# Will this change to a Trainium2 kernel pass its check?

The kernel runs 3 model parts in a row (bitnet, griffin, tinyllama) on the 8 cores of one Trainium2 chip. It is written with Tile and Bass and kept as a source tree under src/, which a build step joins into one file. The check builds it, runs it in the instruction-level simulator with the race detector on, and compares the outputs with a reference. The source before the change passes.

## The change

~~~diff
--- a/src/bitnet/inputs.py
+++ b/src/bitnet/inputs.py
@@ -23,6 +23,8 @@
 def turn(k):
     nc, a = k.nc, k.arena
     x, ident = a["b_xtok"], a["c_ident"]
+    nc.gpsimd.memset(a["b_ss"][:], 1.0)
+    squares(k, (0, 1))
     for i0 in range(0, KC, 3):
         n = min(3, KC - i0)
         ps = a.bank("tp", (128, 3, TOKENS), BF16)
@@ -33,16 +35,15 @@
                 )
         for i in range(n):
             dst, g = a["b_xT"][:, i0 + i, :], k.rows.col("b_ga", i0 + i)
-            if i == 1 and i0 > 6:
+            if (i0 + i) % 2:
                 nc.scalar.activation(dst, ps[:, i, :], ACT.Copy, scale=g)
             else:
                 nc.vector.tensor_scalar_mul(dst, ps[:, i, :], g)
-def squares(k):
+def squares(k, tiles):
     nc, a = k.nc, k.arena
-    ss = a["b_ss"]
-    nc.gpsimd.memset(ss[:], 1.0)
-    for t, (_, n) in enumerate(TILES):
-        nc.scalar.activation(a["b_junk"][:n], a["b_xtok"][:n, t, :], ACT.Square, accum_out=ss[:n, t : t + 1])
+    for t in tiles:
+        n = TILES[t][1]
+        nc.scalar.activation(a["b_junk"][:n], a["b_xtok"][:n, t, :], ACT.Square, accum_out=a["b_ss"][:n, t : t + 1])
 def scale(k):
     spread(k, k.arena["b_rb"][:], rstd(k, k.arena["b_ss"][:], D, EPS), TILES)
 def residual(k):
--- a/src/bitnet/mlp.py
+++ b/src/bitnet/mlp.py
@@ -52,7 +52,8 @@
         for m in range(4):
             banks.append(Sums(k, 1 if m == 3 else 2, n))
             k.marks[f"b_gate{c}"] = feed(m, order[:HALF])
-        r3 = scales(k, c, sums)
+            if m == 1:
+                r3 = scales(k, c, sums)
         feed(0, order[HALF:])
         spread(k, a[f"b_r3{c}"][:], r3, [(0, own), (own, own)])
     def group(m):
--- a/src/bitnet/plan.py
+++ b/src/bitnet/plan.py
@@ -34,8 +34,8 @@
         Buf("b_xrr", (128, OWNS), BF16, B_QKV, B_WO),
         Buf("b_wgu", (128, KC, 2, FFC), BF16, B_QKV, B_MLP),
         Buf("b_wgur", (128, KC, 2, 64), BF16, B_WO, B_MLP),
-        Buf("b_wd", (128, 3, D), BF16, B_MLP, B_DOWN),
-        Buf("b_wdr", (128, D), BF16, B_MLP, B_DOWN),
+        Buf("b_wd", (128, 3, D), BF16, B_WO, B_DOWN),
+        Buf("b_wdr", (128, D), BF16, B_WO, B_DOWN),
         Buf("b_gated", (128, 2, 2, CHUNKS[0][1]), F32, B_MLP, B_MLP),
     ]
     for c, (_, n) in enumerate(CHUNKS):
--- a/src/bitnet/proj.py
+++ b/src/bitnet/proj.py
@@ -27,7 +27,8 @@
     feed = lambda j, heads: sums[j].feed(0, [(outs[j][1](i), moving(k, c, landed, i, outs[j][2])) for i in heads])
     for heads in ARRIVALS[:2]:
         for j in range(3):
-            feed(j, heads)
+            last = feed(j, heads)
+    k.marks.setdefault("b_proj", last)
     for m in range(2):
         feed(m, ARRIVALS[2])
         nc.vector.tensor_add(x1[:, m, :], sums[m].ps[:], a["b_xr"][:, m, t0 : t0 + n])
--- a/src/bitnet/rotary.py
+++ b/src/bitnet/rotary.py
@@ -1,6 +1,7 @@
 from concourse import bass
 from src.bitnet.config import CHUNKS, OWN, SCALE, TILES, TOKENS
 from src.common.cores import BF16
+from src.common.mm import chain
 def tables(k):
     nc, a = k.nc, k.arena
     cs = a["b_cs"]
@@ -31,6 +32,7 @@
     t1, t2 = (a["b_turn"][:, k.turns % 2, i, :n] for i in range(2))
     nc.vector.tensor_mul(t1, ps, a["b_cosT"][:, row, :n])
     nc.vector.tensor_mul(t2, ps, a["b_sinT"][:, row, :n])
-    nc.vector.tensor_add(dst[0:64, :], t1[0:64, :], t2[64:128, :])
-    nc.vector.tensor_add(dst[64:128, :], t1[64:128, :], t2[0:64, :])
+    out = a.bank("acc", (128, n))
+    chain(nc, out[:], [(a["c_ident"][:], t1), (a["c_swap"][:], t2)])
+    nc.scalar.copy(dst, out[:])
 
--- a/src/common/consts.py
+++ b/src/common/consts.py
@@ -7,6 +7,7 @@
     return [
         Buf("c_ident", (128, 128), BF16, *ALWAYS),
         Buf("c_ones", (128, 128), BF16, *ALWAYS),
+        Buf("c_swap", (128, 128), BF16, *ALWAYS),
         Buf("c_ones8", (8, 1), F32, *ALWAYS),
         Buf("c_half", (8, 2), F32, *ALWAYS),
     ]
@@ -17,6 +18,8 @@
     nc.gpsimd.affine_select(
         ident[:], ones[:], pattern=[[-1, 128]], compare_op=ALU.is_equal, fill=0.0, base=0, channel_multiplier=1
     )
+    for h in range(2):
+        nc.gpsimd.tensor_copy(a["c_swap"][:, 64 * h : 64 * h + 64], ident[:, 64 - 64 * h : 128 - 64 * h])
     nc.vector.memset(a["c_ones8"][:], 1.0)
     for h in range(2):
         nc.vector.tensor_reduce(out=a["c_half"][:, h : h + 1], in_=ident[:8, h:8:2], op=ALU.add, axis=k.X)
--- a/src/griffin/gates.py
+++ b/src/griffin/gates.py
@@ -28,7 +28,6 @@
         for j, (name, bias) in enumerate((("g_tr", 2), ("g_ti", 4))):
             b = h[:, bias + m : bias + m + 1]
             nc.scalar.activation(a[name][:, m, :], banks[m][j], ACT.Tanh, bias=b, scale=0.5)
-    for m in range(2):
         s, keep = h[:, m : m + 1], a["g_tr"][:, m, :]
         nc.scalar.activation(keep, keep, ACT.Exp, bias=s, scale=s)
     for m in range(2):
--- a/src/griffin/inputs.py
+++ b/src/griffin/inputs.py
@@ -16,7 +16,8 @@
         for m in range(2):
             banks[j, m] = Sums(k, 1, TOKENS)
             feed(j, m, ORDER[:HALF])
-    scale = Rstd(k, rows, D, EPS)
+        if j == 0:
+            scale = Rstd(k, rows, D, EPS)
     feed(0, 0, ORDER[HALF:])
     scale.spread(rs[:])
     nc.gpsimd.memset(a["g_u"][:, :, : TAPS - 1], 0.0)
--- a/src/griffin/mlp.py
+++ b/src/griffin/mlp.py
@@ -20,7 +20,8 @@
         return last
     for m in range(GROUPS):
         feed(m, ORDER[:HALF])
-    scale = Rstd(k, rows, D, EPS)
+        if m == 1:
+            scale = Rstd(k, rows, D, EPS)
     for m in range(GROUPS):
         k.marks[f"g_gate{m}"] = feed(m, ORDER[HALF:])
         if m == 0:
--- a/src/schedule.py
+++ b/src/schedule.py
@@ -51,7 +51,6 @@
             tinyllama_in = griffin(k, griffin_in)
             tinyllama(k, *tinyllama_in)
 def bitnet_attention(k):
-    b_inputs.squares(k)
     k.rows.turn(k, first=True)
     b_inputs.turn(k)
     b_att.masks(k)
@@ -79,6 +78,9 @@
     for c in range(2):
         b_proj.project(k, c, mixes)
         x1.append(b_proj.hand_out(k, c))
+        if c == 0:
+            k.stream.hold(k.marks["b_proj"])
+            b_mlp.load_down(k)
     g_gates.constants(k)
     k.arena.enter(stages.B_MLP)
     for c in range(2):
@@ -97,7 +99,7 @@
     return x
 def load_griffin(k):
     k.stream.hold(k.marks["b_gate0"])
-    for load in (b_mlp.load_down, g_in.load, g_gates.load, g_proj.load, g_mlp.load):
+    for load in (g_in.load, g_gates.load, g_proj.load, g_mlp.load):
         load(k)
 def griffin(k, x):
     u = g_in.branches(k, *x)
~~~

## Review

The diff widens the stage ranges of b_wd and b_wdr in src/bitnet/plan.py from B_MLP to B_WO, so their bytes must be free one stage earlier. Which buffers stand beside them in the plan, and what stage ranges do they carry?

~~~text
$ cat -n src/bitnet/plan.py | sed -n '1,60p'
1	from concourse import bass
2	from src.bitnet.config import CHUNKS, D, DH, FFC, KC, MAIN, MIX, OWN, OWNS, TOKENS
3	from src.common.arena import Buf
4	from src.common.cores import BF16, F32
5	from src.common.stages import B_ATT, B_DOWN, B_MLP, B_QKV, B_WO, G_GATE, G_IN, G_WO
6	def buffers():
7	    out = [
8	        Buf("b_xtok", (128, 3, D), BF16, B_QKV, B_QKV),
9	        Buf("b_junk", (128, D), BF16, B_QKV, B_QKV),
10	        Buf("b_xT", (128, KC, TOKENS), BF16, B_QKV, B_QKV),
11	        Buf("b_ss", (128, 3), F32, B_QKV, B_QKV),
12	        Buf("b_rb", (128, TOKENS), F32, B_QKV, B_QKV),
13	        Buf("b_cs", (128, 3, 4, 64), BF16, B_QKV, B_QKV),
14	        Buf("b_cosT", (128, 3, TOKENS), F32, B_QKV, B_QKV),
15	        Buf("b_sinT", (128, 3, TOKENS), F32, B_QKV, B_QKV),
16	        Buf("b_turn", (128, 2, 2, TOKENS), BF16, B_QKV, B_QKV),
17	        Buf("b_wkv", (128, KC, 2, DH), BF16, B_QKV, B_QKV),
18	        Buf("b_wq", (128, KC, 3 * DH), BF16, B_QKV, B_QKV),
19	        Buf("b_vT", (128, TOKENS), BF16, B_QKV, B_QKV),
20	        Buf("b_kT", (128, 2, TOKENS), BF16, B_QKV, B_WO),
21	        Buf("b_v", (128, 2, 3 * DH), BF16, B_QKV, B_WO),
22	        Buf("b_qT", (128, 2, TOKENS), BF16, B_QKV, B_ATT),
23	        Buf("b_qsT", (128, OWNS), BF16, B_QKV, B_ATT),
24	        Buf("b_mask", (128, 128 + TOKENS), BF16, B_QKV, B_ATT),
25	        Buf("b_p", (128, 4, TOKENS), BF16, B_ATT, B_ATT),
26	        Buf("b_pT", (128, 3, 3, 128), BF16, B_ATT, B_ATT),
27	        Buf("b_sm", (128, 3, 8), F32, B_ATT, B_ATT),
28	        Buf("b_mix", (128, MIX), BF16, B_ATT, B_MLP),
29	        Buf("b_wom", (128, KC, MAIN), BF16, B_QKV, B_WO),
30	        Buf("b_wor", (128, KC, 128), BF16, B_QKV, B_WO),
31	        Buf("b_xrtok", (128, 3, MAIN), BF16, B_QKV, B_WO),
32	        Buf("b_xrrtok", (128, 2, 128), BF16, B_QKV, B_WO),
33	        Buf("b_xr", (128, 2, TOKENS), BF16, B_QKV, B_WO),
34	        Buf("b_xrr", (128, OWNS), BF16, B_QKV, B_WO),
35	        Buf("b_wgu", (128, KC, 2, FFC), BF16, B_QKV, B_MLP),
36	        Buf("b_wgur", (128, KC, 2, 64), BF16, B_WO, B_MLP),
37	        Buf("b_wd", (128, 3, D), BF16, B_MLP, B_DOWN),
38	        Buf("b_wdr", (128, D), BF16, B_MLP, B_DOWN),
39	        Buf("b_gated", (128, 2, 2, CHUNKS[0][1]), F32, B_MLP, B_MLP),
40	    ]
41	    for c, (_, n) in enumerate(CHUNKS):
42	        own, c = OWN[c], str(c)
43	        out += [
44	            Buf("b_x1" + c, (128, 2, n), F32, B_WO, G_IN),
45	            Buf("b_x1r" + c, (128, own), F32, B_WO, G_IN),
46	            Buf("b_sq" + c, (128, 2, n), BF16, B_WO, B_MLP),
47	            Buf("b_sqr" + c, (128, own), BF16, B_WO, B_MLP),
48	            Buf("b_xg0" + c, (128, n), BF16, B_WO, B_DOWN),
49	            Buf("b_xg1" + c, (128, n), BF16, B_WO, B_DOWN),
50	            Buf("b_xgr" + c, (128, own), BF16, B_WO, B_DOWN),
51	            Buf("b_st" + c, (1, n + own), F32, B_WO, B_DOWN),
52	            Buf("b_r3" + c, (128, n), F32, B_MLP, B_MLP),
53	            Buf("b_hid" + c, (128, 3, n), BF16, B_MLP, B_DOWN),
54	            Buf("b_hidr" + c, (128, n), BF16, B_WO, B_DOWN),
55	            Buf("b_part" + c, (128, 16 * n + 8 * own), BF16, B_DOWN, G_GATE),
56	            Buf("b_y" + c, (128, 2, n), BF16, G_IN, G_WO),
57	            Buf("b_yr" + c, (128, own), BF16, G_IN, G_IN),
58	            Buf("b_ytok" + c, (own, 2, MAIN), BF16, G_IN, G_WO),
59	            Buf("b_yrtok" + c, (own, 128), BF16, G_IN, G_WO),
60	        ]
~~~

Besides b_wd and b_wdr, the plan keeps b_wom, b_wor, b_wgu, b_xr, b_kT and b_v live at B_WO; b_turn is BF16. Following the schedule hunks: in what order do enter, hold, loads and marks run around attention, projection and load_griffin in src/schedule.py?

~~~text
$ cat -n src/schedule.py | sed -n '22,101p'
22	from src.griffin import proj as g_proj
23	from src.tinyllama import attention as t_att
24	from src.tinyllama import cache as t_cache
25	from src.tinyllama import output as t_out
26	from src.tinyllama import plan as t_plan
27	from src.tinyllama import qkv as t_qkv
28	from src.tinyllama import rotary as t_rot
29	ENGINE = mybir.EngineType
30	ORDERED = {ENGINE.PE, ENGINE.Activation, ENGINE.DVE, ENGINE.Pool, ENGINE.SP}
31	def buffers(rows):
32	    own = consts.buffers() + rows.buffers() + landing.buffers() + norms.buffers()
33	    return own + b_plan.buffers() + g_plan.buffers() + t_plan.buffers()
34	def vectors():
35	    rows = Rows()
36	    for add in (b_plan.rows, g_plan.rows, t_plan.rows):
37	        add(rows)
38	    return rows
39	def run(k):
40	    with k.tc.manual_schedule(engines=ORDERED):
41	        k.rows.load_rows(k, first=True)
42	        b_inputs.load(k)
43	        b_inputs.load_tables(k)
44	        k.cores = Cores(k.nc)
45	        b_qkv.load(k)
46	        b_proj.load(k)
47	        consts.make(k)
48	        with Exchange(k, k.landing.aps() + b_plan.landings(k) + k.outputs.aps()) as k.exchange:
49	            mixes = bitnet_attention(k)
50	            griffin_in = bitnet_mlp(k, mixes)
51	            tinyllama_in = griffin(k, griffin_in)
52	            tinyllama(k, *tinyllama_in)
53	def bitnet_attention(k):
54	    b_inputs.squares(k)
55	    k.rows.turn(k, first=True)
56	    b_inputs.turn(k)
57	    b_att.masks(k)
58	    k.rows.load_rows(k)
59	    b_inputs.load_residual(k)
60	    kv = b_qkv.kv(k)
61	    b_inputs.scale(k)
62	    b_rot.tables(k)
63	    b_mlp.load(k)
64	    q0 = b_qkv.q(k, 0)
65	    b_qkv.trade(k, kv)
66	    b_rot.query_tables(k)
67	    b_qkv.turn_q(k, 0, q0)
68	    for head in (1, SHARED):
69	        b_qkv.turn_q(k, head, b_qkv.q(k, head))
70	    k.arena.enter(stages.B_ATT)
71	    mixes = b_att.attention(k)
72	    k.arena.enter(stages.B_WO)
73	    k.rows.turn(k)
74	    b_inputs.residual(k)
75	    return mixes
76	def bitnet_mlp(k, mixes):
77	    b_mlp.pair_up(k)
78	    x1, y = [], {}
79	    for c in range(2):
80	        b_proj.project(k, c, mixes)
81	        x1.append(b_proj.hand_out(k, c))
82	    g_gates.constants(k)
83	    k.arena.enter(stages.B_MLP)
84	    for c in range(2):
85	        weave(b_mlp.gate_up(k, c, *x1[c]), (1, [lambda: load_griffin(k)] if c == 0 else []))
86	    k.arena.enter(stages.B_DOWN)
87	    for c in range(2):
88	        y[c] = b_mlp.down(k, c)
89	    t_rot.matrices(k)
90	    t_rot.mask(k)
91	    k.arena.enter(stages.G_IN)
92	    b_mlp.finish(k, 0, y[0])
93	    x = g_hand.hand_over(k)
94	    b_mlp.finish(k, 1, y[1])
95	    for c in range(2):
96	        b_out.output(k, c)
97	    return x
98	def load_griffin(k):
99	    k.stream.hold(k.marks["b_gate0"])
100	    for load in (b_mlp.load_down, g_in.load, g_gates.load, g_proj.load, g_mlp.load):
101	        load(k)
~~~

The plan lists stage ranges without addresses. Starting from the Buf and bank names in the diff: where in src/common are the arena, the bank function, the Sums and chain helpers and hold defined, and who allocates acc banks there?

~~~text
$ grep -rnE '\.bank\(|Sums\(|def |tile_pool|"acc"|class ' src/common
src/common/sums.py:2:def partial(k, dst, groups, terms):
src/common/sums.py:7:        sums = Sums(k, per, n)
src/common/sums.py:11:def scatter(k, landed, part):
src/common/sums.py:14:def added(k, landed):
src/common/sums.py:16:    sums = Sums(k, 1, n)
src/common/mm.py:5:def chain(nc, out, terms):
src/common/mm.py:10:def side_by_side(nc, outs, steps):
src/common/mm.py:15:class Sums:
src/common/mm.py:16:    def __init__(self, k, groups, n):
src/common/mm.py:19:        self.ps = k.arena.bank("acc", (128, groups * n))
src/common/mm.py:20:    def feed(self, group, terms):
src/common/mm.py:28:    def __getitem__(self, group):
src/common/mm.py:30:def evacuate(k, dst, ps):
src/common/landing.py:8:def buffers():
src/common/landing.py:11:class Landing:
src/common/landing.py:12:    def __init__(self, k):
src/common/landing.py:14:    def aps(self):
src/common/landing.py:16:    def data(self, name, width, at=0):
src/common/landing.py:18:    def sums(self, name, width):
src/common/cores.py:5:class Cores:
src/common/cores.py:6:    def __init__(self, nc):
src/common/outputs.py:3:class Outputs:
src/common/outputs.py:4:    def __init__(self, k, count):
src/common/outputs.py:8:    def aps(self):
src/common/outputs.py:10:    def turn(self, dst, y):
src/common/outputs.py:13:        ps = a.bank("tp", (tile, tiles, 256), BF16)
src/common/outputs.py:21:    def moves(self, i, tok, t0):
src/common/outputs.py:28:    def store(self, i):
src/common/arena.py:7:class Buf:
src/common/arena.py:14:    def bytes(self):
src/common/arena.py:24:def place(bufs, limit=SBUF_BYTES):
src/common/arena.py:29:def _place(bufs, order):
src/common/arena.py:41:class Arena:
src/common/arena.py:42:    def __init__(self, sbuf, psum, bufs):
src/common/arena.py:48:    def enter(self, stage):
src/common/arena.py:51:    def __getitem__(self, name):
src/common/arena.py:57:    def bank(self, tag, shape, dtype=mybir.dt.float32):
src/common/stream.py:4:class Stream:
src/common/stream.py:5:    def __init__(self, k):
src/common/stream.py:7:    def hold(self, until):
(88 lines in all)
~~~

The schedule hunk of the diff puts load_down after project and hand_out of chunk 0, in the loop of lines 79 to 81, while the stage is B_WO; the grep shows acc banks behind Sums at mm.py:19. Hazards to decide: squares for tiles 0 and 1 only, down weights over live bytes, acc slots taken while held, changed accumulation and engine order. How many entries has TILES, imported by inputs.py and rotary.py from config?

~~~text
$ cat -n src/bitnet/config.py | sed -n '1,40p'
1	D = 2560
2	KC = D // 128
3	DH = 128
4	HPP = 5
5	SHARED = 2
6	GROUPS = 4
7	TOKENS = 320
8	CHUNKS = ((0, 256), (256, 64))
9	OWN = (128, 32)
10	OWNS = sum(OWN)
11	TILES = ((0, 128), (128, 128), (256, 64))
12	MIX = 2 * TOKENS + OWNS
13	MAIN = 256
14	REM0 = 2048
15	FF = 3456
16	FFC = FF // 8
17	SCALE = 0.088388348
18	EPS = 1e-06
19	TAIL = 16 * CHUNKS[0][1] + 8 * OWN[0]
~~~

The grep pointed to src/common/arena.py with place, enter and bank at lines 24 to 57. How are addresses assigned from stage ranges, and what does access check?

~~~text
$ cat -n src/common/arena.py | sed -n '1,70p'
1	from dataclasses import dataclass
2	from concourse import mybir
3	SBUF_BYTES = 203 * 1024
4	ALIGN = 32
5	SIZE = {mybir.dt.bfloat16: 2, mybir.dt.float32: 4, mybir.dt.int32: 4}
6	@dataclass(frozen=True)
7	class Buf:
8	    name: str
9	    shape: tuple
10	    dtype: object
11	    first: int
12	    last: int
13	    @property
14	    def bytes(self):
15	        n = SIZE[self.dtype]
16	        for s in self.shape[1:]:
17	            n *= s
18	        return -(-n // ALIGN) * ALIGN
19	ORDERS = (
20	    lambda b: (-b.bytes, b.first, b.name),
21	    lambda b: (-b.bytes * (b.last - b.first + 1), b.name),
22	    lambda b: (-min(b.last - b.first, 8), -b.bytes, b.name),
23	)
24	def place(bufs, limit=SBUF_BYTES):
25	    plans = [_place(bufs, order) for order in ORDERS]
26	    end, offsets = min(plans, key=lambda p: p[0])
27	    assert end <= limit, f"SBUF plan: ends at {end} bytes, limit {limit}"
28	    return offsets
29	def _place(bufs, order):
30	    done, offsets = [], {}
31	    for b in sorted(bufs, key=order):
32	        taken = sorted((o, o + c.bytes) for c, o in done if c.first <= b.last and b.first <= c.last)
33	        at = 0
34	        for lo, hi in taken:
35	            if at + b.bytes <= lo:
36	                break
37	            at = max(at, hi)
38	        done.append((b, at))
39	        offsets[b.name] = at
40	    return max(o + b.bytes for b, o in done), offsets
41	class Arena:
42	    def __init__(self, sbuf, psum, bufs):
43	        self.sbuf, self.psum = sbuf, psum
44	        self.bufs = {b.name: b for b in bufs}
45	        assert len(self.bufs) == len(bufs), "two buffers share a name"
46	        self.offsets = place(bufs)
47	        self.tiles, self.stage = {}, 0
48	    def enter(self, stage):
49	        assert stage > self.stage
50	        self.stage = stage
51	    def __getitem__(self, name):
52	        b = self.bufs[name]
53	        assert b.first <= self.stage <= b.last, f"{name}: stages {b.first} to {b.last}, used in {self.stage}"
54	        if name not in self.tiles:
55	            self.tiles[name] = self.sbuf.tile(list(b.shape), b.dtype, name=name, offset=self.offsets[name])
56	        return self.tiles[name]
57	    def bank(self, tag, shape, dtype=mybir.dt.float32):
58	        return self.psum[tag].tile(list(shape), dtype, name=f"ps_{tag}", tag=tag)
~~~

TILES at config.py:11 has three entries and the third covers tokens 256 to 319, while the diff calls squares with (0, 1); arena.py places buffers by stage overlap and asserts the stage. Does any line of src fill column 2 of b_ss, who else calls squares or load_down, and who uses b_wd, b_turn and the acc tag?

~~~text
$ grep -rnE 'b_ss|squares|load_down|b_wdr?"|b_turn|psum|"acc"|"b_proj"|Rstd\(|b_junk' src
src/main.py:12:BANKS = {"acc": 5, "tp": 2, "misc": 1}
src/main.py:30:        psum = {t: stack.enter_context(tc.psum_pool(name="banks_" + t, bufs=n)) for t, n in BANKS.items()}
src/main.py:32:        k.arena = Arena(sbuf, psum, buffers(k.rows))
src/griffin/inputs.py:19:    scale = Rstd(k, rows, D, EPS)
src/griffin/mlp.py:10:def load_down(k):
src/griffin/mlp.py:23:    scale = Rstd(k, rows, D, EPS)
src/schedule.py:54:    b_inputs.squares(k)
src/schedule.py:100:    for load in (b_mlp.load_down, g_in.load, g_gates.load, g_proj.load, g_mlp.load):
src/schedule.py:115:    for load in (g_mlp.load_down, t_cache.load_weights, t_cache.load_values):
src/common/mm.py:19:        self.ps = k.arena.bank("acc", (128, groups * n))
src/common/arena.py:42:    def __init__(self, sbuf, psum, bufs):
src/common/arena.py:43:        self.sbuf, self.psum = sbuf, psum
src/common/arena.py:58:        return self.psum[tag].tile(list(shape), dtype, name=f"ps_{tag}", tag=tag)
src/common/norms.py:12:def own_sums(k, row, squares):
src/common/norms.py:15:    for group in squares:
src/tinyllama/output.py:12:        ps = a.bank("acc", (128, SEQS))
src/tinyllama/attention.py:7:    banks = [a.bank("acc", (128, OWN * BLOCKS // 2, GROUPS)) for _ in range(2)]
src/tinyllama/attention.py:45:    out = a.bank("acc", (128, COLS))
src/tinyllama/attention.py:66:    out = a.bank("acc", (128, OWN, 2, GROUPS))
src/tinyllama/qkv.py:22:    scale = Rstd(k, sums, D, EPS)
src/tinyllama/qkv.py:26:        ps = a.bank("acc", (128, SEQS))
src/tinyllama/qkv.py:35:    ps = a.bank("acc", (64, OWN))
src/tinyllama/qkv.py:41:    ps = a.bank("acc", (128, GROUPS, OWN))
src/bitnet/inputs.py:40:def squares(k):
src/bitnet/inputs.py:42:    ss = a["b_ss"]
src/bitnet/inputs.py:45:        nc.scalar.activation(a["b_junk"][:n], a["b_xtok"][:n, t, :], ACT.Square, accum_out=ss[:n, t : t + 1])
src/bitnet/inputs.py:47:    spread(k, k.arena["b_rb"][:], rstd(k, k.arena["b_ss"][:], D, EPS), TILES)
src/bitnet/mlp.py:12:def load_down(k):
src/bitnet/mlp.py:14:    k.nc.gpsimd.memset(a["b_wdr"][:], 0.0)
src/bitnet/mlp.py:16:        k.stream.load(a["b_wd"][:, m, :], w[m * 128 : (m + 1) * 128, :])
src/bitnet/mlp.py:17:    k.stream.load(a["b_wdr"][16:64, :], w[384:FFC, :])
src/bitnet/mlp.py:74:    hid, hidr, w, wr, part = a[f"b_hid{c}"], a[f"b_hidr{c}"], a["b_wd"], a["b_wdr"], a[f"b_part{c}"]
src/bitnet/plan.py:9:        Buf("b_junk", (128, D), BF16, B_QKV, B_QKV),
src/bitnet/plan.py:11:        Buf("b_ss", (128, 3), F32, B_QKV, B_QKV),
src/bitnet/plan.py:16:        Buf("b_turn", (128, 2, 2, TOKENS), BF16, B_QKV, B_QKV),
src/bitnet/plan.py:37:        Buf("b_wd", (128, 3, D), BF16, B_MLP, B_DOWN),
src/bitnet/plan.py:38:        Buf("b_wdr", (128, D), BF16, B_MLP, B_DOWN),
src/bitnet/attention.py:44:        self.ps = k.arena.bank("acc", (128, TOKENS))[: self.rows, : self.n]
src/bitnet/attention.py:70:        out = a.bank("acc", (128, 128))[:, : self.rows]
src/bitnet/rotary.py:31:    t1, t2 = (a["b_turn"][:, k.turns % 2, i, :n] for i in range(2))
(42 lines in all)
~~~

Around the first hunk of src/bitnet/inputs.py: how are the rows of b_xtok loaded per tile, and does scale hand all three columns of b_ss to rstd?

~~~text
$ cat -n src/bitnet/inputs.py | sed -n '1,65p'
1	from concourse import bass
2	from src.bitnet.config import CHUNKS, D, EPS, KC, MAIN, OWN, OWNS, REM0, TILES, TOKENS
3	from src.common.cores import BF16
4	from src.common.layout import own_columns
5	from src.common.mm import ACT
6	from src.common.norms import rstd, spread
7	def load(k):
8	    for t, (t0, n) in enumerate(TILES):
9	        k.stream.load(k.arena["b_xtok"][:n, t, :], k.ins["bitnet_x"][t0 : t0 + n, :], packet=2 * D)
10	def load_tables(k):
11	    for at, name in ((0, "cos"), (2, "sin")):
12	        src, dst = k.ins["bitnet_" + name], k.arena["b_cs"]
13	        k.stream.load(dst[:, :2, at, :], src[:256, :].rearrange("(q t) e -> t q e", t=128))
14	        k.stream.load(dst[:64, 2, at, :], src[256:, :])
15	def load_residual(k):
16	    a, cores, x = k.arena, k.cores, k.ins["bitnet_x"]
17	    main = x[:, bass.ds(cores.rank * MAIN, MAIN)]
18	    for t, (t0, n) in enumerate(TILES):
19	        k.stream.small(a["b_xrtok"][:n, t, :], main[t0 : t0 + n, :])
20	    for c, ((t0, _), own) in enumerate(zip(CHUNKS, OWN)):
21	        rows, cols = bass.ds(cores.half * own + t0, own), bass.ds(cores.pair * 128 + REM0, 128)
22	        k.stream.small(a["b_xrrtok"][:own, c, :], x[rows, cols])
23	def turn(k):
24	    nc, a = k.nc, k.arena
25	    x, ident = a["b_xtok"], a["c_ident"]
26	    for i0 in range(0, KC, 3):
27	        n = min(3, KC - i0)
28	        ps = a.bank("tp", (128, 3, TOKENS), BF16)
29	        for i in range(n):
30	            for t, (t0, m) in enumerate(TILES):
31	                nc.tensor.transpose(
32	                    ps[:, i, t0 : t0 + m], x[:m, t, (i0 + i) * 128 : (i0 + i + 1) * 128], ident[:m, :m]
33	                )
34	        for i in range(n):
35	            dst, g = a["b_xT"][:, i0 + i, :], k.rows.col("b_ga", i0 + i)
36	            if i == 1 and i0 > 6:
37	                nc.scalar.activation(dst, ps[:, i, :], ACT.Copy, scale=g)
38	            else:
39	                nc.vector.tensor_scalar_mul(dst, ps[:, i, :], g)
40	def squares(k):
41	    nc, a = k.nc, k.arena
42	    ss = a["b_ss"]
43	    nc.gpsimd.memset(ss[:], 1.0)
44	    for t, (_, n) in enumerate(TILES):
45	        nc.scalar.activation(a["b_junk"][:n], a["b_xtok"][:n, t, :], ACT.Square, accum_out=ss[:n, t : t + 1])
46	def scale(k):
47	    spread(k, k.arena["b_rb"][:], rstd(k, k.arena["b_ss"][:], D, EPS), TILES)
48	def residual(k):
49	    nc, a = k.nc, k.arena
50	    ident = a["c_ident"]
51	    for m in range(2):
52	        ps = a.bank("tp", (128, TOKENS), BF16)
53	        for t, (t0, n) in enumerate(TILES):
54	            nc.tensor.transpose(ps[:, t0 : t0 + n], own_columns(a["b_xrtok"][:n, t, :], m), ident[:n, :n])
55	        nc.vector.tensor_copy(a["b_xr"][:, m, :], ps[:])
56	    ps = a.bank("tp", (128, OWNS), BF16)
57	    for c, own in enumerate(OWN):
58	        at = c * OWN[0]
59	        nc.tensor.transpose(ps[:, at : at + own], a["b_xrrtok"][:own, c, :], ident[:own, :own])
60	    nc.vector.tensor_copy(a["b_xrr"][:], ps[:])
~~~

With the change no line fills column 2 of b_ss with a sum: inputs.py:45 is the writer of b_ss columns, schedule.py:54 its caller, so column 2 keeps the memset 1.0 and scale still passes all columns. load_down writes b_wd at mlp.py:16 and main.py:12 gives acc five slots. Which acc banks are still held when src/bitnet/qkv.py calls the rotary turn that now takes another?

~~~text
$ cat -n src/bitnet/qkv.py | sed -n '1,75p'
1	from concourse import bass
2	from src.bitnet import rotary
3	from src.bitnet.config import CHUNKS, DH, KC, OWN, OWNS, SHARED, TILES, TOKENS
4	from src.common.cores import BF16
5	from src.common.mm import chain, side_by_side
6	from src.common.layout import in_blocks
7	def load(k):
8	    a, half, pair = k.arena, k.cores.half, k.cores.pair
9	    w = {n: in_blocks(k.ins["bitnet_w_" + n]) for n in "kvq"}
10	    for i in range(0, KC, 10):
11	        for j, name in enumerate("kv"):
12	            k.stream.load(a["b_wkv"][:, i : i + 10, j, :], w[name][:, i : i + 10, bass.ds((pair + half) * DH, DH)])
13	    for i in range(0, KC, 10):
14	        k.stream.load(a["b_wq"][:, i : i + 10, :], w["q"][:, i : i + 10, bass.ds(half * 2 * DH, 3 * DH)], packet=6 * DH)
15	def kv(k):
16	    nc, a = k.nc, k.arena
17	    xT, w = a["b_xT"], a["b_wkv"]
18	    ps = [a.bank("acc", (128, TOKENS)) for _ in range(2)]
19	    side_by_side(
20	        nc, [p[:] for p in ps], [[(w[:, i, j, :], xT[:, i, :]) for j in range(2)] for i in range(KC)]
21	    )
22	    return ps
23	def trade(k, ps):
24	    nc, a = k.nc, k.arena
25	    rotary.turn(k, a["b_kT"][:, 0, :], ps[0][:], 0)
26	    nc.vector.tensor_mul(a["b_vT"][:], ps[1][:], a["b_rb"][:])
27	    v, vs = a["b_v"], a.bank("tp", (128, 3 * DH), BF16)
28	    for t, (t0, n) in enumerate(TILES):
29	        nc.tensor.transpose(vs[:n, t * DH : (t + 1) * DH], a["b_vT"][:, t0 : t0 + n], a["c_ident"][:])
30	    parts = ((128, slice(0, 2 * DH)), (TILES[2][1], slice(2 * DH, 3 * DH)))
31	    for n, cols in parts:
32	        nc.scalar.copy(v[:n, 0, cols], vs[:n, cols])
33	    k.exchange.to_sibling(
34	        (a["b_kT"][:, 1, :], a["b_kT"][:, 0, :]), *((v[:n, 1, cols], v[:n, 0, cols]) for n, cols in parts)
35	    )
36	def q(k, head):
37	    a, half = k.arena, k.cores.half
38	    xT = a["b_xT"]
39	    cols = bass.ds((1 - half) * 2 * DH, DH) if head == SHARED else bass.ds(half * DH + head * DH, DH)
40	    w = a["b_wq"][:, :, cols]
41	    ps = a.bank("acc", (128, OWNS if head == SHARED else TOKENS))
42	    if head != SHARED:
43	        chain(k.nc, ps[:], ((w[:, i, :], xT[:, i, :]) for i in range(KC)))
44	        return ps
45	    for c, ((t0, _), own) in enumerate(zip(CHUNKS, OWN)):
46	        tokens, at = bass.ds(half * own + t0, own), c * OWN[0]
47	        chain(k.nc, ps[:, at : at + own], ((w[:, i, :], xT[:, i, tokens]) for i in range(KC)))
48	    return ps
49	def turn_q(k, head, ps):
50	    a = k.arena
51	    dst = a["b_qsT"][:] if head == SHARED else a["b_qT"][:, head, :]
52	    rotary.turn(k, dst, ps[:], 2 if head == SHARED else 1)
~~~

Column 2 of b_ss stays 1.0, so keys and queries of tokens 256 to 319 get another scale. Following b_qT from the plan and the acc bank at attention.py:44: does the softmax subtract a row maximum, or could larger scores overflow to inf?

~~~text
$ cat -n src/bitnet/attention.py | sed -n '1,80p'
1	import numpy as np
2	from concourse import bass
3	from src.bitnet.config import CHUNKS, DH, OWN, SHARED, TILES, TOKENS
4	from src.common.consts import MASKED
5	from src.common.cores import BF16
6	from src.common.mm import ACT, ALU
7	JOBS = [(h, t) for h in range(2) for t in range(3)] + [(SHARED, c) for c in range(2)]
8	LAG_TURN, LAG_MIX = 2, 3
9	def masks(k):
10	    nc, m = k.nc, k.arena["b_mask"]
11	    nc.gpsimd.memset(m[:, :128], 0.0)
12	    nc.gpsimd.affine_select(
13	        m[:, :128], m[:, :128], pattern=[[-1, 128]], compare_op=ALU.is_ge, fill=MASKED, base=0, channel_multiplier=1
14	    )
15	    table = np.zeros((2, 128, TOKENS), np.float32)
16	    for half in range(2):
17	        for (t0, n), own in zip(CHUNKS, OWN):
18	            seen = np.arange(n)[None, :] <= np.arange(own)[:, None] + half * own
19	            table[half, :own, t0 : t0 + n] = np.where(seen, 0.0, MASKED)
20	    table = nc.inline_tensor(table, name="shared_head_masks")
21	    nc.gpsimd.dma_start(m[:, 128:], table.ap()[bass.ds(k.cores.half, 1)].rearrange("o t s -> (o t) s"))
22	def slot(k, head):
23	    pair, half = k.cores.pair, k.cores.half
24	    local = pair + 2 if head == SHARED else pair + half * 3 + head
25	    return (local // 4 + half) % 2
26	class Tile:
27	    def __init__(self, k, i):
28	        self.k, self.i = k, i
29	        self.head, t = JOBS[i]
30	        a = k.arena
31	        if self.head == SHARED:
32	            (t0, n), self.rows, at = CHUNKS[t], OWN[t], t * OWN[0]
33	            self.n, self.q, self.at = t0 + n, a["b_qsT"][:, at : at + self.rows], 2 * TOKENS + at
34	            self.mask, self.first = a["b_mask"][: self.rows, 128 + t0 : 128 + t0 + n], t0
35	        else:
36	            t0, self.rows = TILES[t]
37	            self.n, self.q, self.at = t0 + self.rows, a["b_qT"][:, self.head, t0 : t0 + self.rows], self.head * TOKENS + t0
38	            self.mask, self.first = a["b_mask"][: self.rows, : self.rows], t0
39	        self.p = a["b_p"][: self.rows, i % 4, : self.n]
40	        self.blocks = [(b, n) for b, (t0, n) in enumerate(TILES) if t0 < self.n]
41	    def scores(self):
42	        k, nc = self.k, self.k.nc
43	        keys = k.arena["b_kT"][:, bass.ds(slot(k, self.head), 1), : self.n].rearrange("p o t -> p (o t)")
44	        self.ps = k.arena.bank("acc", (128, TOKENS))[: self.rows, : self.n]
45	        nc.tensor.matmul(self.ps, lhsT=self.q, rhs=keys, start=True, stop=False)
46	        ident = k.arena["c_ident"][: self.rows, : self.rows]
47	        nc.tensor.matmul(self.ps[:, self.first :], lhsT=ident, rhs=self.mask, start=False, stop=True)
48	    def softmax(self):
49	        nc = self.k.nc
50	        nmx, *self.sums = (self.k.arena["b_sm"][: self.rows, j, self.i : self.i + 1] for j in range(3))
51	        nc.vector.reduce_max(nmx, self.ps, axis=self.k.X, negate=True)
52	        nc.scalar.activation(self.p, self.ps, ACT.Exp, bias=nmx, accum_out=self.sums[0])
53	    def normalize(self):
54	        total, inv = self.sums
55	        self.k.nc.vector.reciprocal(inv, total)
56	        self.k.nc.vector.tensor_scalar_mul(self.p, self.p, inv)
57	    def turn(self):
58	        nc, a = self.k.nc, self.k.arena
59	        ps = a.bank("tp", (128, 3, 128), BF16)
60	        self.pT = a["b_pT"][:, self.i % 3]
61	        for b, n in self.blocks:
62	            t0 = TILES[b][0]
63	            nc.tensor.transpose(ps[:n, b, : self.rows], self.p[:, t0 : t0 + n], a["c_ident"][: self.rows, : self.rows])
64	        for n, bs in ((128, slice(0, min(2, len(self.blocks)))), (TILES[2][1], slice(2, len(self.blocks)))):
65	            if bs.start < bs.stop:
66	                copy = nc.scalar.copy if self.i % 2 else nc.vector.tensor_copy
67	                copy(self.pT[:n, bs, : self.rows], ps[:n, bs, : self.rows])
68	    def mix(self):
69	        k, a, nc = self.k, self.k.arena, self.k.nc
70	        out = a.bank("acc", (128, 128))[:, : self.rows]
71	        v = a["b_v"][:].rearrange("t s (b e) -> t s b e", e=DH)[:, bass.ds(slot(k, self.head), 1)]
72	        for b, n in self.blocks:
73	            lhsT = v[:n, :, b, :].rearrange("t o e -> t (o e)")
74	            nc.tensor.matmul(
75	                out, lhsT=lhsT, rhs=self.pT[:n, b, : self.rows], start=b == 0, stop=b == len(self.blocks) - 1
76	            )
77	        nc.scalar.copy(a["b_mix"][:, self.at : self.at + self.rows], out)
78	def send(k, head):
79	    at, n = (2 * TOKENS, sum(OWN)) if head == SHARED else (head * TOKENS, TOKENS)
80	    landed = k.landing.data("b_mix", 8 * n, 8 * at).rearrange("p (r n) -> p r n", r=8)
~~~

The caller in inputs.py gives b_ss to rstd and its result to spread in the norms file, which the grep showed at src/common/norms.py. What does rstd compute from a column of 1.0, how does spread carry it, and which bank does Rstd take when it is built earlier in the Griffin loops?

~~~text
$ cat -n src/common/norms.py | sed -n '1,75p'
1	from src.common.arena import Buf
2	from src.common.consts import ALWAYS
3	from src.common.cores import BF16, F32
4	from src.common.mm import ALU, chain
5	from src.common.rsqrt import rsqrt
6	TILE = 128
7	def buffers():
8	    return [
9	        Buf("n_cols", (TILE, 4, 4), F32, *ALWAYS),
10	        Buf("n_diag", (TILE, 2, 2, TILE), BF16, *ALWAYS),
11	    ]
12	def own_sums(k, row, squares):
13	    nc = k.nc
14	    ps, at = k.arena.bank("misc", (1, 512)), 0
15	    for group in squares:
16	        m = group[0].shape[-1]
17	        chain(nc, ps[:, at : at + m], [(k.arena["c_ones"][:, 0:1], sq) for sq in group])
18	        at += m
19	    nc.vector.tensor_copy(row, ps[:, :at])
20	def share_sums(k, name, row):
21	    rows = k.landing.sums(name, row.shape[-1])
22	    k.exchange.gather((rows, row, "R p n -> S (R p) n"))
23	    return rows
24	def tiles(n):
25	    count = n if n <= TILE else n // 2
26	    return [(t, count) for t in range(0, n, count)]
27	def rstd(k, sums, width, eps, cube=False):
28	    p, j = sums.shape
29	    mean, r, step = (k.arena["n_cols"][:p, i, :j] for i in range(3))
30	    k.nc.vector.tensor_scalar(mean, sums, 1.0 / width, eps, op0=ALU.mult, op1=ALU.add)
31	    rsqrt(k, r, mean, step)
32	    if cube:
33	        k.nc.vector.tensor_mul(step, r, r)
34	        k.nc.vector.tensor_mul(r, step, r)
35	    return r
36	def spread(k, out, r, spans):
37	    nc, a = k.nc, k.arena
38	    ps = a.bank("misc", (128, 512))
39	    for j, (t0, n) in enumerate(spans):
40	        hi, lo = (a["n_diag"][:n, j % 2, i, :n] for i in range(2))
41	        ident, col = a["c_ident"][:n, :n], r[:n, j : j + 1]
42	        nc.vector.tensor_scalar_mul(hi, ident, col)
43	        nc.vector.scalar_tensor_tensor(lo, ident, col, hi, op0=ALU.mult, op1=ALU.subtract)
44	        for i, part in enumerate((hi, lo)):
45	            nc.tensor.matmul(ps[:, t0 : t0 + n], lhsT=a["c_ones"][:n, :], rhs=part, start=i == 0, stop=i == 1)
46	    end = spans[-1][0] + spans[-1][1]
47	    nc.scalar.copy(out, ps[:, :end])
48	class Rstd:
49	    def __init__(self, k, rows, width, eps):
50	        self.k, self.spans = k, tiles(rows.shape[-1])
51	        ps, ones = k.arena.bank("misc", (TILE, 4)), k.arena["c_ones8"][:]
52	        for j, (t0, n) in enumerate(self.spans):
53	            k.nc.tensor.matmul(ps[:n, j : j + 1], lhsT=rows[:, t0 : t0 + n], rhs=ones, start=True, stop=True)
54	        self.r = rstd(k, ps[: self.spans[0][1], : len(self.spans)], width, eps)
55	    def spread(self, out):
56	        spread(self.k, out, self.r, self.spans)
~~~

qkv.py holds two acc banks from kv and one from q0 when trade's rotary turn takes a fourth of five; attention.py:51-52 subtracts the row maximum, so exp cannot overflow for finite scores. norms.py:30 turns the sum 1.0 into a mean of 1/2560 plus 1e-06, and line 31 calls rsqrt, imported from src/common/rsqrt.py. Does that routine stay finite for such a small mean?

~~~text
$ cat -n src/common/rsqrt.py | sed -n '1,40p'
1	from concourse import mybir
2	from src.common.mm import ALU
3	GUESS = 0x5F3759DF
4	STEPS = 3
5	def rsqrt(k, y, x, t):
6	    nc = k.nc
7	    bits = lambda ap: ap.bitcast(mybir.dt.int32)
8	    nc.vector.tensor_scalar(bits(t), bits(x), 1, None, op0=ALU.logical_shift_right)
9	    nc.vector.tensor_scalar(bits(y), bits(t), -1, GUESS, op0=ALU.mult, op1=ALU.add)
10	    for _ in range(STEPS):
11	        nc.vector.scalar_tensor_tensor(t, y, -0.5, y, op0=ALU.mult, op1=ALU.mult)
12	        nc.vector.tensor_mul(t, t, x)
13	        nc.vector.scalar_tensor_tensor(y, t, 1.5, y, op0=ALU.add, op1=ALU.mult)
~~~

The norms file showed that Rstd takes a misc bank, of which main.py:12 gives one, and reads it with the vector engine. Following the hunk of src/bitnet/mlp.py that calls scales inside the loop, and load_down at line 12: which acc and misc banks are held at m == 1, and where do the loads and the memset of b_wdr go?

~~~text
$ cat -n src/bitnet/mlp.py | sed -n '1,72p'
1	from src.bitnet.config import CHUNKS, D, EPS, FFC, KC, MAIN, OWN, REM0, TAIL
2	from src.common.layout import HALF, ORDER, chunks, in_blocks, in_runs
3	from src.common.mm import ACT, Sums, chain
4	from src.common.norms import rstd, spread
5	from src.common.sums import added, partial, scatter
6	def load(k):
7	    a = k.arena
8	    for j, name in enumerate(("gate", "up")):
9	        w = k.ins["bitnet_w_" + name]
10	        k.stream.load(a["b_wgu"][:, :16, j, :], in_runs(w[:REM0, :], 16), packet=2 * FFC)
11	        k.stream.load(a["b_wgu"][:, 16:, j, :], in_blocks(w[REM0:, :]), packet=2 * FFC)
12	def load_down(k):
13	    a, w = k.arena, k.ins["bitnet_w_down"]
14	    k.nc.gpsimd.memset(a["b_wdr"][:], 0.0)
15	    for m in range(3):
16	        k.stream.load(a["b_wd"][:, m, :], w[m * 128 : (m + 1) * 128, :])
17	    k.stream.load(a["b_wdr"][16:64, :], w[384:FFC, :])
18	def pair_up(k):
19	    for j in range(2):
20	        k.nc.gpsimd.tensor_copy(k.arena["b_wgur"][:, :, j, :], k.arena["b_wgu"][:, :, j, FFC - 64 :])
21	    for c in range(2):
22	        k.nc.gpsimd.memset(k.arena[f"b_hidr{c}"][64:, :], 0.0)
23	def scales(k, c, sums):
24	    n, own, a = CHUNKS[c][1], OWN[c], k.arena
25	    ps = a.bank("misc", (own, 4))
26	    for h in range(2):
27	        terms = [(sums[:, h * own : (h + 1) * own], a["c_ones8"][:]), (sums[:, n:], a["c_half"][:, h : h + 1])]
28	        chain(k.nc, ps[:, h : h + 1], terms)
29	    return rstd(k, ps[:, :2], D, EPS, cube=True)
30	def gated(k, dst, c, turn, gate, up):
31	    nc, a = k.nc, k.arena
32	    p, n = dst.shape
33	    relu, act = (a["b_gated"][:p, turn % 2, j, :n] for j in range(2))
34	    nc.scalar.activation(relu, gate, ACT.Relu)
35	    nc.vector.tensor_mul(act, relu, up)
36	    nc.vector.tensor_mul(relu, relu, a[f"b_r3{c}"][:p])
37	    nc.vector.tensor_mul(dst, act, relu)
38	def gate_up(k, c, landed, sums):
39	    a, n, own = k.arena, CHUNKS[c][1], OWN[c]
40	    w, wr = a["b_wgu"], a["b_wgur"][:].rearrange("p i j n -> p i (j n)")
41	    rest = landed[:, 16 * n :].rearrange("p (j b t) -> p j b t", j=4, b=2)
42	    rhs = chunks(landed, n) + [rest[:, j] for j in range(4)]
43	    order = [*ORDER, *range(16, KC)]
44	    banks = []
45	    def feed(m, part):
46	        if m == 3:
47	            return banks[m].feed(0, [(wr[:, i, :], rhs[i]) for i in part])
48	        for j in range(2):
49	            last = banks[m].feed(j, [(w[:, i, j, m * 128 : (m + 1) * 128], rhs[i]) for i in part])
50	        return last
51	    def first():
52	        for m in range(4):
53	            banks.append(Sums(k, 1 if m == 3 else 2, n))
54	            k.marks[f"b_gate{c}"] = feed(m, order[:HALF])
55	        r3 = scales(k, c, sums)
56	        feed(0, order[HALF:])
57	        spread(k, a[f"b_r3{c}"][:], r3, [(0, own), (own, own)])
58	    def group(m):
59	        if m:
60	            feed(m, order[HALF:])
61	        gated(k, a[f"b_hid{c}"][:, m, :], c, m, banks[m][0], banks[m][1])
62	    def last():
63	        feed(3, order[HALF:])
64	        up = a["b_gated"][64:128, 0, 1, :n]
65	        k.nc.scalar.copy(up, banks[3].ps[64:128, :])
66	        relu, act = a["b_gated"][:64, 0, 0, :n], a["b_gated"][:64, 1, 0, :n]
67	        k.nc.scalar.activation(relu, banks[3].ps[:64, :], ACT.Relu)
68	        k.nc.vector.tensor_mul(act, relu, up)
69	        k.nc.vector.tensor_mul(relu, relu, a[f"b_r3{c}"][:64])
70	        k.nc.vector.tensor_mul(a[f"b_hidr{c}"][:64], act, relu)
71	    return [first] + [lambda m=m: group(m) for m in range(3)] + [last]
72	def down(k, c):
~~~

rsqrt.py:10-13 runs three Newton steps from a bit-level guess, so a mean near 1/2560 gives a finite root. mlp.py:25 takes the misc bank at m == 1, and lines 14 to 17 write the down weights on Pool and the stream. Those lines show no tenants of the early bytes and no holders of acc beyond this function. Does the lost third tile give wrong values?

## Verdict

1. The change moves the squares into turn with tiles (0, 1), and drops schedule.py:54, the caller found by grep. config.py:11 has three TILES; the third holds tokens 256 to 319.
2. Before, inputs.py:44-45 summed the squares of all three. Now column 2 of b_ss keeps the memset 1.0. scale (inputs.py:47) still passes the whole tile; norms.py:30 makes the mean 1/2560 + 1e-06, and spread writes its reciprocal root into b_rb for those tokens. V is multiplied by b_rb at qkv.py:26.
3. rsqrt.py:10-13 stays finite, and attention.py:51-52 subtracts the row maximum, so NaN or inf is unlikely. The memory is written and still allocated, so this is no bad read.
4. Rotary takes an acc bank: kv holds two, q0 one, trade's output is the fourth of five (main.py:12, qkv.py:18, 25, 41). These lines show no cycle.
5. b_wd and b_wdr from B_WO: arena.py:32 separates buffers with overlapping stages, arena.py:53 permits the new call. Who held the bytes earlier, the hold, and the SBUF total were not read; open, weighed as less likely.
6. The earlier scales and Rstd take the single misc bank (mlp.py:25, norms.py:51); their arrival waits were not read in full. The gates, c_swap and b_proj mark hunks are likewise open.
7. The lost third sum weighs most: attention of tokens 256 to 319 is wrongly scaled.

Forecast: wrong values.

## The check

~~~text
tile_stack_bitnet_griffin_tinyllama.py: 41 modules, 1674 lines
Relative error of output 0 in the simulator: 2.643e+01
Relative error of output 1 in the simulator: 6.934e-03
Relative error of output 2 in the simulator: 6.990e-03
E   AssertionError: relative error 2.642888e+01 > 2e-2 in output 0
E   assert 26.4288847728059 < 0.02
1 failed
~~~

## Finding the cause

The run confirms wrong values: output 0 is off by 26.43 against a limit of 0.02, while outputs 1 and 2 stay below 0.007. In the changed tree, is squares called in any place other than turn, and at which line would a call for tile 2 belong?

~~~text
$ grep -rnE 'squares\(|b_ss"|tensor_scalar_mul\(dst' src
src/tinyllama/rotary.py:17:            nc.vector.tensor_scalar_mul(dst, src, cos[rows])
src/bitnet/inputs.py:26:    nc.gpsimd.memset(a["b_ss"][:], 1.0)
src/bitnet/inputs.py:27:    squares(k, (0, 1))
src/bitnet/inputs.py:41:                nc.vector.tensor_scalar_mul(dst, ps[:, i, :], g)
src/bitnet/inputs.py:42:def squares(k, tiles):
src/bitnet/inputs.py:46:        nc.scalar.activation(a["b_junk"][:n], a["b_xtok"][:n, t, :], ACT.Square, accum_out=a["b_ss"][:n, t : t + 1])
src/bitnet/inputs.py:48:    spread(k, k.arena["b_rb"][:], rstd(k, k.arena["b_ss"][:], D, EPS), TILES)
src/bitnet/plan.py:11:        Buf("b_ss", (128, 3), F32, B_QKV, B_QKV),
~~~

No other call exists: the grep shows squares called at inputs.py:27 with (0, 1), and line 46 as the writer of single b_ss columns. A call after the transposes, past line 41, restores the third tile. Does output 0 then fall below the limit?

The message names output 0 with relative error 26.43 against the limit 0.02. In src/bitnet/inputs.py, line 26 sets b_ss to 1.0 and line 27, set by the change, calls squares with tiles (0, 1). The change also removed b_inputs.squares(k) from src/schedule.py, which had covered every entry of TILES. config.py:11 has a third tile, tokens 256 to 319, so column 2 keeps 1.0 instead of the sum of squares. scale at line 48 passes that column to rstd, whose mean becomes 1/2560 + 1e-06; spread writes the wrong reciprocal root to b_rb for those tokens, and qkv.py:26 multiplies V by it. The wrong V likely carries through the projection into output 0. The patch adds the squares of tile 2 after the turned tiles are evacuated and keeps the early start of tiles 0 and 1.

~~~diff
--- a/src/bitnet/inputs.py
+++ b/src/bitnet/inputs.py
@@ -39,6 +39,7 @@
                 nc.scalar.activation(dst, ps[:, i, :], ACT.Copy, scale=g)
             else:
                 nc.vector.tensor_scalar_mul(dst, ps[:, i, :], g)
+    squares(k, (2,))
 def squares(k, tiles):
     nc, a = k.nc, k.arena
     for t in tiles:
~~~

The build should be accepted, column 2 of b_ss should hold the real sum before scale reads it, and output 0 likely drops below 0.02 beside outputs 1 and 2, so the check likely passes. A remaining risk is the parts of the change that were not read in full.

~~~text
tile_stack_bitnet_griffin_tinyllama.py: 41 modules, 1675 lines
Relative error of output 0 in the simulator: 5.388e-03
Relative error of output 1 in the simulator: 6.934e-03
Relative error of output 2 in the simulator: 6.990e-03
1 passed
~~~

## Why

In src/bitnet/inputs.py the changed turn sets b_ss to 1.0 and calls squares with tiles (0, 1), while src/schedule.py loses the call that covered all three entries of TILES. Column 2 of b_ss, for tokens 256 to 319, therefore keeps 1.0, and scale still passes it to rstd and spreads the result into b_rb. The changed kernel failed with a relative error of 26.43 in output 0; adding only squares(k, (2,)) at the end of turn brought it to 0.005388, and the check passed. The runs do not isolate how the wrong scale travels from b_rb to output 0. In these runs, output 0 was wrong when column 2 of b_ss kept its preset 1.0, and right when every TILES entry had its squares summed before scale.

Read before the verdict: src/bitnet/plan.py:1-60, src/schedule.py:22-101, src/bitnet/config.py:1-40, src/common/arena.py:1-70, src/bitnet/inputs.py:1-65, src/bitnet/qkv.py:1-75, src/bitnet/attention.py:1-80, src/common/norms.py:1-75, src/common/rsqrt.py:1-40, src/bitnet/mlp.py:1-72.
